# Will this change to a Trainium2 kernel pass its check?

The kernel runs 3 model parts in a row (amd135, samvit, qwen05) on the 8 cores of one Trainium2 chip. It is written with Tile and Bass and kept as a source tree under src/, which a build step joins into one file. The check builds it, runs it in the instruction-level simulator with the race detector on, and compares the outputs with a reference. The source before the change passes.

## The change

~~~diff
--- a/src/amd135/attend.py
+++ b/src/amd135/attend.py
@@ -5,7 +5,7 @@
 def unit(k, r, i):
     kind, j = ORDER[i]
     if kind == "E" and j % 2 == 0:
-        k.pe.wait_ge(k.s.ka[r][j // 2], 16)
+        k.pe.wait_ge(k.s.kf[r][j // 2], 16)
     {"E": scores.early, "L": scores.late, "T": scores.flip}[kind](k, r, j)
 def emit(k, r):
     s = k.s
--- a/src/amd135/columns.py
+++ b/src/amd135/columns.py
@@ -33,7 +33,7 @@
     pe.wait_ge(s.ex, m + 1)
     if w == 0:
         pe.wait_ge(s.va, r + 1)
-        pe.wait_ge((s.vr0, s.vr1)[r], 16)
+        pe.wait_ge(s.vf, 16 * r + 16)
         if 3 * r + g:
             pe.wait_ge(s.mi, 3 * r + g)
     for hd in range(2):
--- a/src/amd135/finish.py
+++ b/src/amd135/finish.py
@@ -1,9 +1,8 @@
-from src.amd135.config import LAYERS
 from src.common import exchange, sends
 def hand_over(k, value):
     t, s = k.t, k.s
     k.pool.wait_ge(s.x, value)
-    exchange.wait_credits(k, s.crd, LAYERS)
+    exchange.wait_credits(k, s.crd, 1)
     exchange.scatter_rows(k, t.xs[:], t.xb[:], s.xa, s.lxa)
     sends.to_rank0(k, lambda r: k.y0_all[:, r], t.xb[:], s.y0a, s.ly0)
 
--- a/src/amd135/gather.py
+++ b/src/amd135/gather.py
@@ -1,27 +1,40 @@
-from src.amd135.config import PAIRS
+from src.amd135.config import LAYERS, PAIRS
 from src.amd135.qkv import PIECES
 from src.common import exchange
+from src.common.kinds import BF, P
+def buffers(k):
+    shared = lambda name, shape: k.nc.dram_tensor(name, shape, BF, addr_space="Shared")
+    k.keys_all = [[shared(f"keys{r}{g}", [P, 8, 256]) for g in range(PIECES)] for r in range(LAYERS)]
+    k.values_all = [shared(f"values{r}", [P, 8, 780]) for r in range(LAYERS)]
 def keys_and_values(k, r):
     t, s = k.t, k.s
-    if r:
-        exchange.wait_credits(k, s.crd, r)
     for g in range(PIECES):
         k.pool.wait_ge(s.kt, 3 * r + g + 1)
         piece = t.kT[:, 2 * g : 2 * g + 2].rearrange("p c n -> p (c n)")
-        exchange.gather(k, t.kg[:, :, 256 * g : 256 * g + 256], piece, s.ka[r][g], s.lk)
+        exchange.gather(k, k.keys_all[r][g][:, :, :], piece, s.ka[r][g], s.lk)
     k.pool.wait_ge(s.va, r + 1)
-    exchange.gather_rows(k, t.vg, t.vA[:].rearrange("p h e -> p (h e)"), (s.vr0, s.vr1)[r], s.lv)
+    exchange.gather_rows(k, k.values_all[r][:, :, :], t.vA[:].rearrange("p h e -> p (h e)"), (s.vr0, s.vr1)[r], s.lv)
     in_order(k, r)
+def fetch(k, r):
+    t, s, sp = k.t, k.s, k.sp
+    if r:
+        sp.wait_ge(s.pvd, 12 * r)
+        sp.wait_ge(s.kl, 6 * r)
+    for g in range(PIECES):
+        sp.wait_ge(s.ka[r][g], exchange.SHARED)
+        sp.dma_start(t.kg[:, :, 256 * g : 256 * g + 256], k.keys_all[r][g][:, :, :]).then_inc(s.kf[r][g], 16)
+    sp.wait_ge((s.vr0, s.vr1)[r], exchange.SHARED)
+    sp.dma_start(t.vg[:], k.values_all[r][:, :, :]).then_inc(s.vf, 16)
 def in_order(k, r):
     t, s = k.t, k.s
     src = t.kg[:].rearrange("p r (h b i) -> p h b r i", h=PAIRS, b=8)
     for hp in range(PAIRS):
         if hp % 2 == 0:
-            k.pool.wait_ge(s.ka[r][hp // 2], exchange.ARRIVED)
+            k.pool.wait_ge(s.kf[r][hp // 2], 16)
         out = t.kt[:, hp].rearrange("p (b r i) -> p b r i", b=8, r=8)
         k.pool.tensor_copy(out, src[:, hp]).then_inc(s.kl, 1)
-def release(k, r):
+def release(k):
     s = k.s
-    k.pool.wait_ge(s.pvd, 12 * r + 12)
+    k.pool.wait_ge(s.pvd, 12 * LAYERS)
     exchange.give_credits(k, s.crd, s.crl)
 
--- a/src/common/exchange.py
+++ b/src/common/exchange.py
@@ -1,9 +1,10 @@
 from src.common.kinds import CORES
 ARRIVED = 16
+SHARED = 32
 def gather(k, dst, src, arrived, left):
     k.pool.remote_dma_broadcast_einops(dst, src, remote_sem=arrived, local_sem=left, repeat="R p f -> S p R f")
 def gather_rows(k, dst, src, arrived, left):
-    k.pool.remote_dma_broadcast_einops(dst[:], src, remote_sem=arrived, local_sem=left, repeat="R (b i) f -> S (R i) b f", sizes={"i": 16})
+    k.pool.remote_dma_broadcast_einops(dst, src, remote_sem=arrived, local_sem=left, repeat="R (b i) f -> S (R i) b f", sizes={"i": 16})
 def scatter_rows(k, dst, src, arrived, left):
     k.pool.remote_dma_broadcast_einops(dst, src, remote_sem=arrived, local_sem=left, rearrange="R (S i) f -> S (R i) f", sizes={"i": 16})
 def give_credits(k, credit, left):
--- a/src/common/signals.py
+++ b/src/common/signals.py
@@ -1,7 +1,7 @@
 NAMES = """
 x xb ss ht tp rs cs st3 rv
 qkv rp kr va tk kt qt
-lk lv vr0 vr1 kl crd crl
+lk lv vr0 vr1 vf kl crd crl
 mx mxf st ex pvd mi tm mt o
 gu sg hid th hT2 dn
 hx rx lhx px lpx po xr
@@ -17,5 +17,6 @@
         for name in NAMES:
             setattr(self, name, tc.alloc_semaphore(name))
         self.ka = [[tc.alloc_semaphore(f"ka{r}{g}") for g in range(3)] for r in range(2)]
+        self.kf = [[tc.alloc_semaphore(f"kf{r}{g}") for g in range(3)] for r in range(2)]
         self.ld = [tc.alloc_semaphore(f"ld{i}") for i in range(slots)]
 
--- a/src/schedule.py
+++ b/src/schedule.py
@@ -40,14 +40,13 @@
     consts.load_turns(k)
     stream.fill_all(k, 1, first[1:3], used[1:])
     consts.load_masks(k)
-    k.sp.wait_ge(s.lk, 48)
+    gather.fetch(k, 0)
     stream.fill_all(k, 3, first[3:], used[3:])
-    k.sp.wait_ge(s.lv, 16)
     stream.fill_all(k, LOADS, second[0:3], used[LOADS:])
     k.sp.wait_ge(s.px, 16)
     stream.fill_all(k, LOADS + 3, second[3:], used[LOADS + 3 :])
     consts.load_later(k)
-    k.sp.wait_ge(s.lv, 32)
+    gather.fetch(k, 1)
     consts.load_bias(k)
     n, loads = sam_config.FIRST_LOAD, list(sam_plan.loads(k))
     stream.fill_all(k, n, loads[0:3], used[n:])
@@ -62,7 +61,8 @@
     stream.fill_all(k, q_config.FIRST_LOAD, q_plan.loads(k), used[3:])
 def amd135(k):
     s = k.s
-    tensors = k.used(AMD135) + [k.y0_all[:, :, :]]
+    shared = [d[:, :, :] for d in (*k.keys_all[0], *k.keys_all[1], *k.values_all)]
+    tensors = k.used(AMD135) + [k.y0_all[:, :, :]] + shared
     with k.tc.tile_critical(done=k.ended(tensors, (s.ep, s.ea, s.ev, s.eg, s.es))):
         feed(k)
         for r in range(LAYERS):
@@ -86,7 +86,8 @@
             out.turned(k, r, 1)
             out.product(k, r, 1, weight)
             out.residual(k, r)
-            gather.release(k, r)
+            if r == 1:
+                gather.release(k)
             norm.rms(k, 2 * r + 1, 2 * r + 1, consts.gain(k, 12 + 6 * r), EPS)
             halves.swap_rows(k, r, True)
             if r == 1:
@@ -95,8 +96,8 @@
             halves.send_part(k, r)
             halves.residual(k, r, k.t.xb[:] if r == LAYERS - 1 else k.t.x[:])
         finish.hand_over(k, 2 * LAYERS)
-        for sem, n in ((s.lk, 48), (s.lv, 16), (s.crl, 16)):
-            k.pool.wait_ge(sem, n * LAYERS)
+        for sem, n in ((s.lk, 48 * LAYERS), (s.lv, 16 * LAYERS), (s.crl, 16)):
+            k.pool.wait_ge(sem, n)
         k.pool.wait_ge(s.lxa, 16)
         k.pool.wait_ge(s.ly0, 4)
         k.close((s.dn, 4), (s.po, 2), (s.x, 4))
@@ -159,6 +160,7 @@
     nc = k.nc
     k.y1_all = nc.dram_tensor("y1_all", [P, CORES, 768], BF)
     k.y0_all = nc.dram_tensor("y0_all", [P, CORES, 768], BF)
+    gather.buffers(k)
     first_meeting(k)
     consts.load(k)
     consts.build(k)
~~~

## Review

The diff moves the gather of keys and values from SBUF into Shared DRAM tensors and lets the SP queue fetch them. What does src/schedule.py place before and after each wait in the feed?

~~~text
$ cat -n src/schedule.py | sed -n '1,80p'
1	from concourse import mybir
2	from src.amd135 import attend, finish, gather, mlp, plan, qkv
3	from src.amd135.config import EPS, LAYERS, LOADS
4	from src.common import consts, halves, norm, out, pe, stream
5	from src.common.arena import RING
6	from src.common.kinds import BF, CORES, P
7	from src.qwen05 import begin, cache
8	from src.qwen05 import config as q_config
9	from src.qwen05 import finish as q_finish
10	from src.qwen05 import mix as q_mix
11	from src.qwen05 import mlp as q_mlp
12	from src.qwen05 import norm as q_norm
13	from src.qwen05 import out as q_out
14	from src.qwen05 import plan as q_plan
15	from src.qwen05 import qkv as q_qkv
16	from src.qwen05 import scores as q_scores
17	from src.samvit import attend as sam_attend
18	from src.samvit import config as sam_config
19	from src.samvit import finish as sam_finish
20	from src.samvit import mlp as sam_mlp
21	from src.samvit import plan as sam_plan
22	from src.samvit import qkv as sam_qkv
23	from src.samvit import swap
24	AMD135 = """ring kg vg kt eye mask maskw vecs cs csr x xb hT ra rb kr qr kT vA qT mE mL mT pT rs4 mix mixT sg hid hidT stat
25	xs brow hank turn mnew tabT vrow gains hank32 cs2 tq tabB kn hB rB pr po"""
26	SAMVIT = "ring eye vecs brow hank x xb hT kT vA qT mE mT pT rs4 mix mixT hid hidT stat lnst xs kp vp kn kpos xq hB pr po"
27	QWEN05 = """ring eye vecs turn ones ones32 mnew stat kpos xq pgh pgx yq qx qa qs qm qh qk qc qg qn vt ma mb mc nm d28 qw qwn rq qo
28	ph px sq hq yp ys yb yo"""
29	def first_meeting(k):
30	    t, nc = k.t, k.nc
31	    nc.gpsimd.memset(t.knock[:], 0.0)
32	    with k.tc.collective(replica_groups=[list(range(CORES))], shared_outs=[t.knocks[:]], sems=1) as cc:
33	        inc = cc.remote_dma_broadcast_einops(t.knocks[:], t.knock[:], remote_sem=cc.sems[0], repeat="R p f -> S p R f")
34	        cc.wait_inc(cc.sems[0], inc, acquire=[t.knocks[:]], block_collective=True)
35	def feed(k):
36	    s = k.s
37	    used = [None] * RING + plan.used(s, 0) + plan.used(s, 1)
38	    first, second = (list(plan.loads(k, r)) for r in range(LAYERS))
39	    stream.fill_all(k, 0, first[0:1], used)
40	    consts.load_turns(k)
41	    stream.fill_all(k, 1, first[1:3], used[1:])
42	    consts.load_masks(k)
43	    k.sp.wait_ge(s.lk, 48)
44	    stream.fill_all(k, 3, first[3:], used[3:])
45	    k.sp.wait_ge(s.lv, 16)
46	    stream.fill_all(k, LOADS, second[0:3], used[LOADS:])
47	    k.sp.wait_ge(s.px, 16)
48	    stream.fill_all(k, LOADS + 3, second[3:], used[LOADS + 3 :])
49	    consts.load_later(k)
50	    k.sp.wait_ge(s.lv, 32)
51	    consts.load_bias(k)
52	    n, loads = sam_config.FIRST_LOAD, list(sam_plan.loads(k))
53	    stream.fill_all(k, n, loads[0:3], used[n:])
54	    k.sp.wait_ge(s.pvd, 24)
55	    cache.load(k)
56	def feed_more(k):
57	    s = k.s
58	    used, n, loads = plan.used(s, 0)[5:] + plan.used(s, 1) + sam_plan.used(s), sam_config.FIRST_LOAD, list(sam_plan.loads(k))
59	    k.sp.wait_ge(s.xa, 16)
60	    stream.fill_all(k, n + 3, loads[3:], used)
61	    k.sp.wait_ge(s.lpv, 16)
62	    stream.fill_all(k, q_config.FIRST_LOAD, q_plan.loads(k), used[3:])
63	def amd135(k):
64	    s = k.s
65	    tensors = k.used(AMD135) + [k.y0_all[:, :, :]]
66	    with k.tc.tile_critical(done=k.ended(tensors, (s.ep, s.ea, s.ev, s.eg, s.es))):
67	        feed(k)
68	        for r in range(LAYERS):
69	            norm.rms(k, 2 * r, 2 * r, consts.gain(k, 6 * r), EPS)
70	            if r == 0:
71	                consts.build_turns(k)
72	                k.pe.wait_ge(s.ht, 2)
73	                pe.warm(k, 5, 8)
74	            qkv.products(k, r)
75	            qkv.turns(k, r)
76	            qkv.leave(k, r)
77	            if r == 0:
78	                consts.build_masks(k)
79	            gather.keys_and_values(k, r)
80	            if r == 1:
~~~

In the diff, the fetch for layer 1 stands after the fill of second[3:] at line 48 and load_later at line 49. What do lines 80 to 159 of src/schedule.py set for the order of attention, the release and the closing waits?

~~~text
$ cat -n src/schedule.py | sed -n '80,159p'
80	            if r == 1:
81	                consts.spread_bias(k)
82	            attend.emit(k, r)
83	            weight = lambda c, r=r: stream.row(k, *plan.narrow(r, plan.WO + c), 768)
84	            out.product(k, r, 0, weight)
85	            out.turn(k, r, 1)
86	            out.turned(k, r, 1)
87	            out.product(k, r, 1, weight)
88	            out.residual(k, r)
89	            gather.release(k, r)
90	            norm.rms(k, 2 * r + 1, 2 * r + 1, consts.gain(k, 12 + 6 * r), EPS)
91	            halves.swap_rows(k, r, True)
92	            if r == 1:
93	                consts.build_later(k)
94	            mlp.emit(k, r)
95	            halves.send_part(k, r)
96	            halves.residual(k, r, k.t.xb[:] if r == LAYERS - 1 else k.t.x[:])
97	        finish.hand_over(k, 2 * LAYERS)
98	        for sem, n in ((s.lk, 48), (s.lv, 16), (s.crl, 16)):
99	            k.pool.wait_ge(sem, n * LAYERS)
100	        k.pool.wait_ge(s.lxa, 16)
101	        k.pool.wait_ge(s.ly0, 4)
102	        k.close((s.dn, 4), (s.po, 2), (s.x, 4))
103	def samvit(k):
104	    s = k.s
105	    tensors = k.used(SAMVIT) + [k.y1_all[:, :, :]]
106	    with k.tc.tile_critical(done=k.ended(tensors, (s.ep, s.ea, s.ev, s.eg, s.es))):
107	        feed_more(k)
108	        sam_finish.begin(k)
109	        norm.layer(k, sam_config.NORM, 0, sam_config.X0, sam_config.G_A, sam_config.B_A, sam_config.EPS)
110	        sam_qkv.products(k)
111	        sam_qkv.leave(k)
112	        swap.keys_and_values(k)
113	        cache.turn(k)
114	        sam_attend.emit(k)
115	        weight = lambda i: stream.row(k, *sam_plan.narrow(sam_plan.WO + i), 768)
116	        out.product(k, sam_config.ROUND, 0, weight, (sam_qkv.bias(k, sam_config.B_O), k.t.brow))
117	        out.turn(k, sam_config.ROUND, 1)
118	        out.turned(k, sam_config.ROUND, 1)
119	        out.product(k, sam_config.ROUND, 1, weight)
120	        out.residual(k, sam_config.ROUND)
121	        norm.layer(k, sam_config.NORM + 1, 1, sam_config.X0 + 1, sam_config.G_M, sam_config.B_M, sam_config.EPS)
122	        halves.swap_rows(k, sam_config.ROUND, False)
123	        sam_mlp.emit(k)
124	        halves.send_part(k, sam_config.ROUND)
125	        halves.residual(k, sam_config.ROUND, k.t.xb[:])
126	        sam_finish.hand_over(k)
127	        k.sp.wait_ge(s.y0a, 32)
128	        for sem, n in ((s.lpk, 16), (s.lpv, 16), (s.ly1, 4), (s.lhx, 26), (s.lpx, 48)):
129	            k.pool.wait_ge(sem, n)
130	        k.close((s.dn, 6), (s.po, 3), (s.x, 7))
131	def qwen05(k):
132	    t, s = k.t, k.s
133	    tensors = k.used(QWEN05)
134	    with k.tc.tile_critical(done=k.ended(tensors, (s.ep, s.ea, s.ev, s.eg, s.es))):
135	        begin.emit(k)
136	        q_norm.emit(k, t.qx[:], q_config.G_A, t.qh[:], 1, 1, 0)
137	        q_finish.clear(k)
138	        q_qkv.products(k)
139	        q_qkv.turns(k)
140	        q_scores.products(k)
141	        q_scores.maxima(k)
142	        q_scores.weights(k)
143	        q_mix.products(k)
144	        q_mix.leave(k)
145	        q_out.product(k)
146	        q_norm.emit(k, t.px[:], q_config.G_M, t.ph[:], 9, 19, 3)
147	        q_out.gather(k)
148	        q_mlp.products(k)
149	        q_mlp.gates(k)
150	        q_mlp.down(k)
151	        q_finish.emit(k)
152	        for sem, n in ((s.lpg, 32), (s.ly2, 4)):
153	            k.pool.wait_ge(sem, n)
154	        for arm in k.pool.switch_core_id(n=128):
155	            if arm.logical % 8 == 0:
156	                k.pool.wait_ge(s.lhq, 16)
157	        k.close((s.qp, 13), (s.qa, 3), (s.qd, 28))
158	def run(k):
159	    nc = k.nc
~~~

The fill of second[3:] stands ahead of the layer 1 fetch on sp, so its used waits matter. Which loads and used counts does the amd135 plan list?

~~~text
$ grep -rnE . src/amd135/plan.py
1:from src.amd135.config import LOADS
2:from src.common.stream import blocks, chunks, rows
3:WK, WQ, WV, WO = 0, 6, 12, 18
4:def narrow(r, c):
5:    return LOADS * r + c // 8, 768 * (c % 8)
6:def gate(r, c):
7:    return LOADS * r + 3, 1024 * c
8:def up(r, c):
9:    return LOADS * r + 4, 1024 * c
10:def down(r, c):
11:    return LOADS * r + 5, 768 * c
12:def loads(k, r):
13:    w = {n: rows(k.ins["amd135_w_" + n][r], 6) for n in ("q", "k", "v", "gate", "up")}
14:    wo, wd = chunks(k.ins["amd135_w_o"][r]), blocks(k.ins["amd135_w_down"][r], 512)
15:    yield (0, w["k"]), (6 * 768, w["q"][:, 0:2])
16:    yield (0, w["q"][:, 2:6]), (4 * 768, w["v"][:, 0:4])
17:    yield (0, w["v"][:, 4:6]), (2 * 768, wo)
18:    for name in ("gate", "up"):
19:        yield (0, w[name][:, 0:3]), (3 * 1024, w[name][:, 3:6])
20:    yield (0, wd[0]), (4 * 768, wd[1])
21:def used(s, r):
22:    return [(s.qkv, 3 * r + 2), (s.qkv, 3 * r + 3), (s.o, r + 1), (s.gu, 8 * r + 8), (s.gu, 8 * r + 8), (s.dn, 2 * r + 2)]
~~~

How a fill waits for a ring slot is still open beside the plan. What do the lines of src/common/stream.py do with the used list?

~~~text
$ grep -rnE . src/common/stream.py
1:from src.common.arena import RING
2:def fill_all(k, first, loads, used):
3:    for i, pieces in enumerate(loads):
4:        fill(k, first + i, pieces, used[i])
5:def fill(k, n, pieces, used):
6:    assert len(pieces) == 2
7:    if used is not None:
8:        k.sp.wait_ge(*used)
9:    for at, src in pieces:
10:        rows, width = src.shape[1], src.shape[2]
11:        dst = k.t.ring[: src.shape[0], n % RING, at : at + rows * width].rearrange("p (r w) -> p r w", r=rows)
12:        k.sp.dma_start(dst, src).then_inc(k.s.ld[n % RING], 16)
13:def rows(matrix, count):
14:    return matrix.rearrange("(p c) w -> p c w", c=count)
15:def blocks(matrix, n):
16:    return matrix.rearrange("(j p c) w -> j p c w", p=128, c=n // 128)
17:def chunks(matrix):
18:    return matrix.rearrange("(c p) w -> p c w", p=128)
19:def row(k, n, at, width):
20:    return k.t.ring[:, n % RING, at : at + width]
~~~

The stream lets sp wait ahead of a fill where its entry in the used list is not None; feed begins that list with RING entries of None. Closing waits stand at lines 98 to 101 of src/schedule.py. The ring length was not shown. What does the arena set for RING, and in which rows do kg, vg, kT and vA lie?

~~~text
$ grep -rnE . src/common/arena.py
1:from concourse import mybir
2:from src.common.kinds import BF, F32, P
3:BYTES = {BF: 2, F32: 4}
4:RING, SLOT = 10, 6144
5:ROWS = [
6:    ("ring", [RING, SLOT], BF, None),
7:    ("kg", [8, 768], BF, None),
8:    ("vg", [8, 780], BF, None),
9:    ("kt", [6, 1024], BF, None),
10:    ("eye", [3, P], BF, None),
11:    ("mask", [8, 64], BF, None),
12:    ("maskw", [2, P], BF, None),
13:    ("vecs", [96], F32, None),
14:    ("brow", [768], BF, None),
15:    ("cs", [4, 32], F32, None),
16:    ("csr", [4, 32], F32, None),
17:    ("hank", [2, 6, 256], BF, None),
18:    ("turn", [5, P], BF, None),
19:    ("ones", [P], BF, None),
20:    ("ones32", [P], F32, None),
21:    ("mnew", [14], BF, None),
22:    ("tabT", [640], F32, None),
23:    ("vrow", [P], BF, None),
24:    ("gains", [76], BF, None),
25:    ("x", [768], F32, None),
26:    ("xb", [768], BF, None),
27:    ("hT", [6, P], BF, None),
28:    ("ra", [768], BF, None),
29:    ("rb", [768], BF, None),
30:    ("kr", [768], BF, None),
31:    ("qr", [768], BF, None),
32:    ("kT", [6, P], BF, None),
33:    ("vA", [12, 65], BF, None),
34:    ("qT", [6, P], BF, None),
35:    ("mE", [3, 66], BF, None),
36:    ("mL", [6], BF, None),
37:    ("mT", [3, P], BF, None),
38:    ("pT", [4, 2, 512], BF, None),
39:    ("rs4", [3, 4], F32, None),
40:    ("mix", [768], BF, None),
(122 lines in all)
~~~

Which tiles do load_turns, load_masks and load_later write in src/common/consts.py, and which waits stand there?

~~~text
$ grep -rnE 'def |dma_start|wait_ge|then_inc|tensor_copy|k\.t\.|t\.[a-z]+' src/common/consts.py
15:def token(i, core):
17:def tables(nc):
31:def load(k):
36:    nc.sync.dma_start(t.xb[:], x[k.me])
37:    nc.scalar.dma_start(t.tabA[:], a[:, :])
39:        out = t.gains[:, 12 * i : 12 * i + 12].rearrange("p (l c) -> p l c", l=2)
40:        nc.scalar.dma_start(out, ins[name][:, :].rearrange("l (p c) -> p l c", c=6))
41:def build(k):
44:    v.tensor_copy(t.eye[:], t.tabA[:].rearrange("p (n f) -> p n f", n=3))
45:    v.tensor_copy(t.vecs[:, 0:24], t.gains[:, 0:24])
46:    v.tensor_copy(t.x[:], t.xb[:])
47:    nc.gpsimd.memset(t.stat[:, 15:16], -0.5)
48:    nc.gpsimd.memset(t.vA[:], 1.0)
49:    nc.gpsimd.memset(t.mE[:], 0.0)
50:    nc.gpsimd.memset(t.mT[:], 0.0)
51:    nc.gpsimd.memset(t.pT[:, 1], 0.0)
52:    nc.gpsimd.memset(t.ones[:], 1.0)
53:    nc.gpsimd.memset(t.ones32[:], 1.0)
54:    nc.gpsimd.memset(t.brow[:], 0.0)
55:def load_turns(k):
59:        k.sp.dma_start(t.cs2[:, j], turn[k.me]).then_inc(s.lt, 16)
60:def load_masks(k):
62:    k.sp.dma_start(t.tq[:], k.tab_rows[k.me]).then_inc(s.lm, 16)
63:    k.sp.dma_start(t.tabB[:], k.tab_keys[:, :].broadcast_to([P, 512])).then_inc(s.lm, 16)
64:def build_turns(k):
66:    v.wait_ge(s.lt, 32)
67:    v.tensor_copy(t.cs[:, 0:2], t.cs2[:])
68:    v.tensor_scalar(t.cs[:, 2:4], t.cs2[:], 0.125, None, ALU.mult).then_inc(s.ct, 1)
69:    v.wait_ge(s.ct, 1)
70:def build_masks(k):
72:    v.wait_ge(s.lm, 32)
73:    v.tensor_scalar(t.mask[:], t.tabB[:].rearrange("p (r i) -> p r i", r=8), t.tq[:], NEG, ALU.is_gt, ALU.mult).then_inc(s.ct, 1)
74:    v.wait_ge(s.ct, 2)
75:    rows = t.mask[:, :, 0:32].rearrange("p r (u i) -> p u r i", u=2)
76:    v.tensor_copy(t.maskw[:].rearrange("p u (r i) -> p u r i", r=8), rows).then_inc(s.ct, 1)
77:    k.pe.wait_ge(s.ct, 3)
78:def load_later(k):
81:        sp.dma_start(t.gains[:, col : col + n], ins[name][:].rearrange("(p c) -> p c", c=n)).then_inc(s.lc, 16)
83:        sp.dma_start(t.vrow[row : row + n, :], ins[name][:].rearrange("(n p) -> n p", p=P)).then_inc(s.lc, 16)
86:        dst = t.vrow[TURNS + i : TURNS + i + 1, :].rearrange("p (n e) -> p n e", n=4)
(68 lines in all)
~~~

The diff sets SHARED to 32 where ARRIVED is 16, so the count per broadcast decides. Where does lib/concourse define the remote semaphore increment for a broadcast, and for a Shared DRAM destination?

~~~text
$ grep -rnE 'def remote_dma_broadcast|addr_space.*Shared|Shared.*addr_space|remote_sem.*(inc|2|16|32)|is_shared|shared_dram|Shared DRAM|shared HBM' lib/concourse
(library or docs, not printed)
~~~

The arena gives RING as 10 and kg, vg, kt, kT and vA as separate rows; the increment was not shown, but the search pointed to lib/concourse/bass.py, lines 811 and 855, and to pair-shared HBM in bass_interp.py and race_detector.pyi. What do lines 811 to 890 say of increments and of Shared destinations?

~~~text
$ cat -n lib/concourse/bass.py | sed -n '811,890p'
(library or docs, not printed)
~~~

Beside the counts, the pair sharing decides whether one core's arrivals cover all bytes. What do the docs pages say of pair-shared HBM?

~~~text
$ grep -rnE '[Pp]air-shared|addr_space|[Ss]hared.*(pair|HBM)|pair.*[Ss]hare' docs
(library or docs, not printed)
~~~

The remote_dma_broadcast_einops of bass.py (lines 811 to 846) passes its arguments on to super() and states no increment, and the docs search pointed to memories/03-hbm.md, which says that core pairs share HBM and gives no semaphore count. What do the stubs in lib/concourse say of a Shared destination, its semaphore increments and its writers?

~~~text
$ grep -rnE 'Shared"?.*(dest|out|write|twice|increment|sem|pair|DRAM)|pair-shared|once per (pair|HBM)|sibling.*(shar|write)|def remote_dma_broadcast_einops\(' lib/concourse/bass_rust.pyi
grep: lib/concourse/bass_rust.pyi: No such file or directory
~~~

The path named for the stub does not exist, so the question on a Shared destination's increments and writers is open. Which lines of lib/concourse join a remote broadcast with a Shared or pair-shared DRAM destination?

~~~text
$ grep -rnE '^[^=]*(([Bb]roadcast|RDMA|remote[ _-](DMA|dma|write|sem)|einops|increment|descriptor|each pair|one core of).*(Shared|pair-shared|shared by the pair|pair'"'"'s HBM)|(Shared|pair-shared|both cores).*([Bb]roadcast|RDMA|remote[ _-](DMA|dma|write|sem)|einops|increment|twice|one core of))' lib/concourse
(library or docs, not printed)
~~~

The search pointed to bass_interp.py line 5061 and tile.py line 743, and the increment for a Shared destination stays unshown. Which lines in lib/ tie remote_sem counts, arrivals or writers to a pair, a sibling or a Shared destination, so that 32 can be judged?

~~~text
$ grep -rnE 'remote_sem.*(pair|both|Shared|twice|32|sibling|cores)|(pair|both|twice|sibling|HBM).*(remote_sem|arriv|out_ap|writes|same bytes|WAW)|(out_ap|destination|dest)[^=]*Shared|Shared[^=]*(destination|dest|out_ap|arriv)|arriv.*(pair|sibling|Shared)' lib/concourse
(library or docs, not printed)
~~~

The search showed no line that ties remote_sem counts to a Shared destination for this broadcast, so the count of 32 and the ordering against the sibling stay open. The waits in feed read from src/schedule.py, src/amd135/plan.py and src/common/arena.py do not form a cycle.

## Verdict

1. The change gathers keys and values into Shared DRAM, one set per layer, and sp fetches them into kg and vg; kf and vf replace the arrival waits of pe and pool.
2. Credits for layer 1 guarded kg and vg against remote writes. Now the diff has separate buffers per layer, and fetch for layer 1 waits locally for pvd 12 and kl 6 before it overwrites kg and vg. One round of credits remains, and finish waits for one round.
3. Queue order: RING is 10 (arena.py line 4). Fills 10 and 11 wait for layer 0 uses of qkv, and px 16 is waited for both before and after the change. Fills 12 to 14, which wait for o and gu of layer 0, follow fetch 1. None of the used waits read there needs layer 1 attention, so no cycle shows; the increments behind px were not read.
4. vf reaches 16 with the first fetch and 32 with the second, which waits for pvd 12; each kf has one increment of 16.
5. The old waits on lk and lv in feed are gone. Whether a tile written there shares bytes with kT or vA was not read in full; this is open.
6. The risk that weighs most is SHARED 32 and the sibling's writes to the same bytes. No line read gives the increment. The doubled count likely covers the copies for both cores of a pair, which would order the fetch after both. It is weighed as open, and a pass is likely.

Forecast: passes.

## The check

~~~text
tile_stack_amd135_samvit_qwen05.py: 43 modules, 1685 lines
Relative error of output 0 in the simulator: 5.981e-03
Relative error of output 1 in the simulator: 7.603e-03
Relative error of output 2 in the simulator: 8.292e-03
1 passed
~~~

## What the pass rests on

The check passed, so the count of 32 is met and no race was reported; what the doubled count stands for is not shown. The line that carries this is SHARED in src/common/exchange.py. When a wait value lies below the full sum of unordered remote increments, does the race detector name RaceCondition or SemaphoreRace?

~~~text
$ grep -rnE 'SemaphoreRace|RaceCondition' lib/concourse/race_detector.pyi
(library or docs, not printed)
~~~

Which lines of src/ use SHARED or ARRIVED, so that the smallest patch to the count touches just the two kinds of waits in the fetch?

~~~text
$ grep -rnE 'SHARED|ARRIVED' src
src/common/exchange.py:2:ARRIVED = 16
src/common/exchange.py:3:SHARED = 32
src/common/exchange.py:13:    k.pool.wait_ge(credit, ARRIVED * rounds)
src/amd135/gather.py:24:        sp.wait_ge(s.ka[r][g], exchange.SHARED)
src/amd135/gather.py:26:    sp.wait_ge((s.vr0, s.vr1)[r], exchange.SHARED)
~~~

The stub names SemaphoreRace as a kind of RaceCondition (lines 41 and 42) and points to line 141 on descriptors; SHARED stands in two waits, gather.py lines 24 and 26. What do lines 85 to 150 of race_detector.pyi say of partial counts?

~~~text
$ cat -n lib/concourse/race_detector.pyi | sed -n '85,150p'
(library or docs, not printed)
~~~

Lines 85 to 150 did not say how a partial count is reported; they describe messages of delivery and the ring proof. Does the kernel fail when SHARED is halved, and under which name?

SHARED = 32 in src/common/exchange.py line 3 is the count of arrivals that sp waits for in gather.py lines 24 and 26 before it reads keys_all and values_all. It likely covers every copy that is sent to the core and to its sibling on the same Shared DRAM tensor. With 16, sp likely goes on when any half of the increments has come, so nothing orders its read behind the other copies, and the kernel should fail with a SemaphoreRace, as different increments can meet the wait.

~~~diff
--- a/src/common/exchange.py
+++ b/src/common/exchange.py
@@ -1,6 +1,6 @@
 from src.common.kinds import CORES
 ARRIVED = 16
-SHARED = 32
+SHARED = 16
 def gather(k, dst, src, arrived, left):
     k.pool.remote_dma_broadcast_einops(dst, src, remote_sem=arrived, local_sem=left, repeat="R p f -> S p R f")
 def gather_rows(k, dst, src, arrived, left):
~~~

The build should accept the kernel, and the race detector should stop the run with a SemaphoreRace on a ka semaphore at the wait of sp in gather.py line 24, since different increments can bring it to 16.

~~~text
tile_stack_amd135_samvit_qwen05.py: 43 modules, 1685 lines
E   concourse.bass_interp.WorkerRaceCondition: Worker process crashed during simulation: 6 (exit code 1), 7 (exit code 1)
E   Worker 6 raised bass_rust.SemaphoreRace: SP (I-218) waits for semaphore $187 ka00 >= 16, which can be met by core 5 (I-423) (incremented it to 4), core 6 (I-423) (incremented it to 8), core 7 (I-423) (incremented it to 12), core 3 (I-423) (incremented it to 16) and also by core 1 (I-423) (incremented it to 20), core 4 (I-423) (incremented it to 24), core 0 (I-423) (incremented it to 28), core 2 (I-423) (incremented it to 32): on hardware the wait may pass after either.
E   (The other workers' errors are in this exception's `raised`, and on stderr.)
1 failed
~~~

## Why

In the changed kernel, sp copies keys_all and values_all from Shared DRAM into kg and vg after waiting for SHARED, 32, on the ka semaphores and on vr0 or vr1 (src/amd135/gather.py). That kernel passed. With SHARED at 16, worker 6 raised SemaphoreRace on ka00: its message lists increments of 4 from each of eight cores, up to 32, so different cores' increments could bring it to 16. That run lowered the key and value waits together, and the printed error names only ka00. The runs isolate neither the reason for the doubled count nor the pvd and kl waits or the dropped credit round. Arrival waits of 16 held while the broadcasts wrote kg and vg; on the Shared tensors waits of 32 held, and lowering them all to 16 failed.

Read before the verdict: src/schedule.py:1-80, src/schedule.py:80-159, lib/concourse/bass.py:811-890.
